# Will this change to a Trainium2 kernel pass its check?

The kernel runs 3 model parts in a row (unet, mamba780, pythia1b) on the 8 cores of one Trainium2 chip. It is written with Tile and Bass and kept as a source tree under src/, which a build step joins into one file. The check builds it, runs it in the instruction-level simulator with the race detector on, and compares the outputs with a reference. The source before the change passes.

## The change

~~~diff
--- a/src/common/exchange.py
+++ b/src/common/exchange.py
@@ -14,11 +14,15 @@
     def straight(piece, a, b):
         to_all(k, buf[:, 0:8, a:b], wide[:, a:b], "R p t -> S p R t", arrival(k, n, piece), local)
     k.pool.wait_ge(sem, value - 1)
+    if n == 2:
+        probe(k, "g2")
     straight("A", 0, cut)
     k.pool.wait_ge(sem, value)
     for h in range(2):
         to_all(k, buf[:, 8 + h, 0:width], fold[h : 32 * js : 2, :], "R (j c) t -> S (R c) (j t)", arrival(k, n, "F"), local, j=js)
     straight("B", cut, width)
+    if n == 2:
+        probe_wait(k, "g2")
 def engines(rank):
     mask = get_cc_xor_peer_info(rank, rank).peer_dma_mask
     return [e for e in range(16) if mask >> e & 1]
@@ -47,6 +51,25 @@
         r = arm.logical % CORES
         if r:
             k.pool.wait_ge(k.sem("p2p"), calls * len(engines(r)))
+            k.pool.wait_ge(k.sem("in.x"), 35)
+        else:
+            k.pool.nop()
+DBG = {"g2": [("in.x", 32), ("in.g", 16), ("in.v1", 32), ("in.v", 256), ("in.grp", 1), ("in.pe", 3), ("in.dv", 9)],
+       "p24": [("un.qa", 2), ("un.qd", 3), ("un.cv", 4), ("un.res", 2), ("un.sc", 6), ("un.mx", 12), ("un.st", 10)],
+       "po": [("mc.ac", 5), ("mc.pe", 5), ("mc.dv", 6), ("md.ac", 7), ("md.dv", 9), ("md.pe", 1), ("mf.pe", 5)]}
+def probe(k, name):
+    for arm in k.pool.switch_core_id(n=128):
+        r = arm.logical % CORES
+        if r == 0:
+            k.pool.nop()
+            continue
+        peer = get_cc_xor_peer_info(arm.logical, r)
+        k.pool.remote_sem_update(k.sem(DBG[name][r - 1][0]), k.sem("in.x"), peer.peer_pid, peer.peer_routing_id, 1 << engines(r)[0])
+def probe_wait(k, name):
+    for arm in k.pool.switch_core_id(n=128):
+        if arm.logical % CORES == 0:
+            for r in range(1, CORES):
+                k.pool.wait_ge(k.sem(DBG[name][r - 1][0]), DBG[name][r - 1][1] + 1)
         else:
             k.pool.nop()
 
--- a/src/mamba/output.py
+++ b/src/mamba/output.py
@@ -1,4 +1,4 @@
-from src.common.exchange import to_all
+from src.common.exchange import probe, probe_wait, to_all
 from src.common.kernel import ALU, AXIS, BF
 from src.common.roots import by_act
 from src.common.stream import RING, TURN, ring
@@ -39,8 +39,10 @@
     p.wait_ge(k.sem("mg.sq"), 1)
     to_all(k, s["ssg24"][:].unsqueeze(2), s["ssq"][128 - LAST : 128, 2:3], "R p i -> S p R i", here, sent)
     p.wait_ge(k.sem("mo.p24"), 1)
+    probe(k, "p24")
     for n in range(3):
         to_all(k, s["r24"][:, :, 512 * n : 512 * n + 512], s["p24"][32 * n : 32 * n + LAST, :], "R (h a) c -> S (R a) h c", here, sent, h=2)
+    probe_wait(k, "p24")
 def sum24(k, bank):
     s, pe, v, dv = k.sb, k.pe, k.dve, k.sem("mo.dv24")
     bank_s = bank[:, 12 * LAST : 13 * LAST]
--- a/src/pythia/output.py
+++ b/src/pythia/output.py
@@ -1,4 +1,4 @@
-from src.common.exchange import deal, to_all
+from src.common.exchange import deal, probe, probe_wait, to_all
 from src.common.kernel import ALU, AXIS
 from src.common.stream import RING, TURN, ring
 from src.common.turn import columns, turn
@@ -31,7 +31,9 @@
     v.wait_ge(k.sem("po.pe"), 1)
     v.tensor_copy(s["po"][:].rearrange("p c t -> p (c t)"), bank[:, 0 : TOK * CHUNKS]).then_inc(dv, 1)
     p.wait_ge(dv, 3)
+    probe(k, "po")
     deal(k, s["rv"][:], s["po"][:].rearrange("p c t -> p (c t)"), "R p (S f) -> S p R f", k.sem("po.r"), k.sem("mg.l"))
+    probe_wait(k, "po")
 def reduce_dve(k):
     s, v, dv = k.sb, k.dve, k.sem("po.dv")
     v.wait_ge(k.sem("po.r"), 16)
~~~

## Review

The diff adds probe and probe_wait to src/common/exchange.py; probe raises semaphores such as in.x, in.g and mc.ac on core 0 from other cores, and probe_wait waits for them there. What do the whole of to_all, deal, arrival and the function around the p2p wait look like before the change?

~~~text
$ cat -n src/common/exchange.py | sed -n '1,75p'
1	from concourse.replica_groups import get_cc_xor_peer_info
2	from src.common.kernel import CORES
3	PIECES = 64
4	def to_all(k, dst, src, pattern, arrived, local, **sizes):
5	    return k.pool.remote_dma_broadcast_einops(dst, src, remote_sem=arrived, local_sem=local, repeat=pattern, sizes=sizes or None)
6	def deal(k, dst, src, pattern, arrived, local):
7	    return k.pool.remote_dma_broadcast_einops(dst, src, remote_sem=arrived, local_sem=local, rearrange=pattern)
8	def arrival(k, n, piece):
9	    return k.sem(f"ag{n % 2}{piece}")
10	def gather160(k, n, buf, wide, fold, cut, sem, value):
11	    width = wide.shape[1]
12	    js = width // 128
13	    local = k.sem(f"agl{n}")
14	    def straight(piece, a, b):
15	        to_all(k, buf[:, 0:8, a:b], wide[:, a:b], "R p t -> S p R t", arrival(k, n, piece), local)
16	    k.pool.wait_ge(sem, value - 1)
17	    straight("A", 0, cut)
18	    k.pool.wait_ge(sem, value)
19	    for h in range(2):
20	        to_all(k, buf[:, 8 + h, 0:width], fold[h : 32 * js : 2, :], "R (j c) t -> S (R c) (j t)", arrival(k, n, "F"), local, j=js)
21	    straight("B", cut, width)
22	def engines(rank):
23	    mask = get_cc_xor_peer_info(rank, rank).peer_dma_mask
24	    return [e for e in range(16) if mask >> e & 1]
25	GAIN = sum(len(engines(r)) for r in range(1, CORES))
26	def to_rank0(k, moves, sem):
27	    for arm in k.pool.switch_core_id(n=128):
28	        r = arm.logical % CORES
29	        if r == 0:
30	            k.pool.nop()
31	            continue
32	        peer = get_cc_xor_peer_info(arm.logical, r)
33	        assert peer.peer_dma_mask == sum(1 << e for e in engines(r))
34	        todo = moves(r)
35	        for i, (dst, src) in enumerate(todo):
36	            mask = sum(1 << e for e in engines(r)[i :: len(todo)])
37	            k.pool.remote_dma(dst, src, k.sem(sem), k.sem("p2p"), peer.peer_pid, peer.peer_routing_id, mask)
38	def on_rank0_wait(k, sem, value, ready):
39	    for arm in k.pool.switch_core_id(n=128):
40	        if arm.logical % CORES == 0:
41	            k.pool.wait_ge(k.sem(sem), value)
42	        else:
43	            k.pool.nop()
44	    k.pool.nop().then_inc(k.sem(ready), 1)
45	def sends_done(k, calls):
46	    for arm in k.pool.switch_core_id(n=128):
47	        r = arm.logical % CORES
48	        if r:
49	            k.pool.wait_ge(k.sem("p2p"), calls * len(engines(r)))
50	        else:
51	            k.pool.nop()
~~~

Those lines show to_all, deal, arrival and sends_done without any probe; sends_done waits only on p2p. The diff makes in.x the local semaphore of each probe and raises six other in. semaphores on core 0. Where in src is each in. semaphore incremented or waited for?

~~~text
$ grep -rnE '"in\.(x|g|v1|v|grp|pe|dv)"|sem\(f|"in\."' src
src/mamba/rows.py:38:    return k.sem(f"mr.e{WHO[x]}"), WHO[: x + 1].count(WHO[x])
src/mamba/rows.py:59:        deal(k, k.sb["rb"][:, BLOCKS[j], part], src[:, part], "R (S a) c -> S (R a) c", k.sem(f"mr.r{j}"), k.sem("mr.l"))
src/mamba/rows.py:62:    for wait in ((k.sem(f"mr.r{j}"), 48), *waits):
src/mamba/rows.py:77:        k.act.dma_start(out=dst, in_=src).then_inc(k.sem(f"mo.own{j}"), 16)
src/schedule.py:12:    (eng or k.sp).wait_ge(k.sem(f"agl{n}"), PIECES)
src/schedule.py:197:        k.pool.wait_ge(k.sem(f"mo.own{j}"), 48)
src/schedule.py:201:        k.pool.wait_ge(k.sem(f"agl{n}"), PIECES)
src/common/arena.py:33:            fin = k.sem(f"{name}.{e}")
src/common/stream.py:4:    return k.sem(f"w{i % RING}")
src/common/exchange.py:9:    return k.sem(f"ag{n % 2}{piece}")
src/common/exchange.py:13:    local = k.sem(f"agl{n}")
src/unet/conv.py:36:        a.wait_ge(k.sem(f"agl{n - 1}"), PIECES)
src/unet/conv.py:46:    v.wait_ge(k.sem("in.pe"), 1)
src/unet/conv.py:47:    k.pe.wait_ge(k.sem("in.grp"), 1)
src/unet/conv.py:62:    v.wait_ge(k.sem("in.dv"), 9)
src/unet/load.py:11:    s, ins, ld = k.sb, k.ins, k.sem("in.x")
src/unet/load.py:16:    k.sp.dma_start(out=s["groups_f"][:], in_=table[:, 128:640]).then_inc(k.sem("in.g"), 16)
src/unet/load.py:18:        k.act.dma_start(out=s["vrow"][i : i + 1, :], in_=ins[f"unet_{name}"].unsqueeze(0)).then_inc(k.sem("in.v1"), 16)
src/unet/load.py:21:    k.act.wait_ge(k.sem("in.g"), 16)
src/unet/load.py:22:    k.act.copy(s["groups"][:], s["groups_f"][:]).then_inc(k.sem("in.grp"), 1)
src/unet/load.py:24:    s, ins, lv = k.sb, k.ins, k.sem("in.v")
src/unet/load.py:43:    ld, dv, tp = k.sem("in.x"), k.sem("in.dv"), k.sem("in.pe")
src/unet/load.py:58:    s, v, pe, dv, tp = k.sb, k.dve, k.pe, k.sem("in.dv"), k.sem("in.pe")
src/unet/load.py:60:    v.wait_ge(k.sem("in.v1"), 32)
src/unet/load.py:68:    s, v, pe, dv, tp = k.sb, k.dve, k.pe, k.sem("in.dv"), k.sem("in.pe")
src/unet/load.py:70:    v.wait_ge(k.sem("in.v"), 16 * (NV - 2 + 8))
src/unet/qkv.py:36:    a.wait_ge(k.sem("in.dv"), 9)
~~~

The diff also uses the un., mc., md. and mf. names in its table DBG. Where is each of these fourteen semaphores incremented or waited for in src?

~~~text
$ grep -rnE '"(un\.(qa|qd|cv|res|sc|mx|st)|mc\.(ac|pe|dv)|md\.(ac|dv|pe)|mf\.pe)"' src
src/mamba/decay.py:5:    s, v, a, dv, ac = k.sb, k.dve, k.act, k.sem("md.dv"), k.sem("md.ac")
src/mamba/decay.py:29:    s, pe, v, a, dv, ac = k.sb, k.pe, k.dve, k.act, k.sem("md.dv"), k.sem("md.ac")
src/mamba/decay.py:32:    pe.matmul(bank[:, 18:36], s["ones_f"][:], s["da"][:]).then_inc(k.sem("md.pe"), 1)
src/mamba/decay.py:33:    v.wait_ge(k.sem("md.pe"), 1)
src/mamba/decay.py:43:    s, pe, a, fp, fa = k.sb, k.pe, k.act, k.sem("mf.pe"), k.sem("mf.ac")
src/mamba/decay.py:46:        pe.wait_ge(k.sem("md.dv"), 9)
src/mamba/conv.py:8:    k.dve.memset(k.sb["uS"][:, :, 0:LEFT], 0.0).then_inc(k.sem("mc.dv"), 1)
src/mamba/conv.py:13:    v.tensor_tensor(k.sb["uS"][:, x, LEFT : LEFT + 384], k.ps[1 + x][:, 0:384], k.sb["Rb"][:], ALU.mult).then_inc(k.sem("mc.dv"), 1)
src/mamba/conv.py:16:    pe.wait_ge(k.sem("mc.dv"), 2 + PLACE[x])
src/mamba/conv.py:20:    mm.then_inc(k.sem("mc.pe"), 1)
src/mamba/conv.py:24:    a.wait_ge(k.sem("mc.pe"), 1 + x)
src/mamba/conv.py:25:    a.activation(out, k.ps[1 + x][:, 0:384], ACT.Silu).then_inc(k.sem("mc.ac"), 1)
src/mamba/ssd.py:9:    pe.wait_ge(k.sem("mc.ac"), 2)
src/mamba/ssd.py:24:    pe.wait_ge(k.sem("mc.ac"), 5)
src/mamba/ssd.py:42:    v.wait_ge(k.sem("md.ac"), 7)
src/unet/conv.py:9:    pe, cv = k.pe, k.sem("un.cv")
src/unet/conv.py:60:    vec, v, cv = k.sb["vec"], k.dve, k.sem("un.cv")
src/unet/conv.py:72:    s, vec, v, cv, dv = k.sb, k.sb["vec"], k.dve, k.sem("un.cv"), k.sem("un.res")
src/unet/attention.py:12:        pe.wait_ge(k.sem("un.qa"), 1)
src/unet/attention.py:13:        pe.wait_ge(k.sem("un.qd"), 1)
src/unet/attention.py:15:        pe.wait_ge(k.sem("un.qa"), 2)
src/unet/attention.py:16:        pe.wait_ge(k.sem("un.qd"), 2)
src/unet/attention.py:18:        pe.wait_ge(k.sem("un.mx"), 2 * t - 2)
src/unet/attention.py:22:    pe.matmul(hi[:], q[64:128, at : at + 128], key[64:128, :]).then_inc(k.sem("un.sc"), 1)
src/unet/attention.py:25:    v.wait_ge(k.sem("un.sc"), t + 1)
src/unet/attention.py:28:        v.tensor_reduce(k.sb["negm"][:, head, col : col + 1], k.ps[bank][:], AXIS.X, ALU.max, negate=True).then_inc(k.sem("un.mx"), 1)
src/unet/attention.py:35:    k.pe.wait_ge(k.sem("un.mx"), value)
src/unet/attention.py:38:    mm.then_inc(k.sem("un.st"), 1)
src/unet/attention.py:47:        pe.wait_ge(k.sem("un.qa"), 2)
src/unet/attention.py:48:        pe.wait_ge(k.sem("un.qd"), 2)
src/unet/attention.py:50:        pe.wait_ge(k.sem("un.qd"), 3)
src/unet/attention.py:56:    mm.then_inc(k.sem("un.st"), 1)
src/unet/attention.py:58:        a.wait_ge(k.sem("un.st"), 5)
src/unet/attention.py:60:    a.wait_ge(k.sem("un.st"), 2 + rt if rt < 3 else 6)
src/unet/attention.py:71:    mm.then_inc(k.sem("un.st"), 1)
src/unet/attention.py:72:    a.wait_ge(k.sem("un.st"), 7 + pair)
src/unet/attention.py:79:        k.pe.wait_ge(k.sem("un.mx"), 12)
src/unet/attention.py:86:        mm.then_inc(k.sem("un.st"), 1)
src/unet/attention.py:94:    mm.then_inc(k.sem("un.st"), 1)
src/unet/attention.py:99:    a.wait_ge(k.sem("un.st"), 9 + i)
(43 lines in all)
~~~

All seven in. semaphores are named in src/unet/load.py, and the listing of un., mc., md. and mf. uses was printed up to 40 of 43 lines. The order of the engine programs decides which counts are final when another core's probe lands. How do the first 80 lines of src/schedule.py order these uses?

~~~text
$ cat -n src/schedule.py | sed -n '1,80p'
1	from concourse import mybir
2	from src.common import arena, stream
3	from src.common.exchange import GAIN, PIECES, arrival, on_rank0_wait, sends_done
4	from src.common.kernel import BF
5	from src.common.warm import warm
6	from src.common.tables import EXP, GELU, SILU, SQRT, load_table
7	from src.mamba import conv as m_conv, decay, gate, norm, output as m_output, plan as mamba, prep, proj, rows, ssd
8	from src.pythia import attention as p_attention, ffn, norm as p_norm, output as p_output, plan as pythia, prep as p_prep, qkv as p_qkv
9	from src.unet import attention, conv, load, output, plan as unet
10	from src.unet.config import TAPS
11	def after_gather(k, n, eng=None):
12	    (eng or k.sp).wait_ge(k.sem(f"agl{n}"), PIECES)
13	def unet_layer(k):
14	    load.dmas(k)
15	    stream.issue(k, unet.L_C1, unet.taps(k, 1, TAPS[:2]))
16	    q, key = unet.query_key(k, "q"), unet.query_key(k, "k")
17	    load.turn(k)
18	    prep.columns_begin(k)
19	    rows.squares_begin(k)
20	    prep.masks(k)
21	    conv.block1(k)
22	    load.late_dmas(k)
23	    k.act.wait_ge(arrival(k, 0, "B"), 16)
24	    prep.dmas(k)
25	    warm(k, 22, k.ps[7])
26	    conv.convolve1(k)
27	    after_gather(k, 0)
28	    stream.issue(k, unet.L_C2, unet.taps(k, 2, TAPS) + q[:1])
29	    conv.block2(k)
30	    after_gather(k, 1)
31	    stream.issue(k, unet.L_K, key[:1] + q[1:] + key[1:])
32	    after_gather(k, 1, k.act)
33	    stream.issue_by(k.act, k.sem("w.v"), unet.value(k))
34	    stream.issue_by(k.act, k.sem("w.o"), unet.out(k))
35	    warm(k, 20, k.ps[0])
36	    conv.convolve2(k)
37	    after_gather(k, 1, k.pool)
38	    stream.issue_by(k.pool, k.sem("w.qkv"), pythia.attention(k, "q"))
39	    conv.block3(k)
40	    after_gather(k, 2)
41	    stream.issue(k, mamba.L_U, mamba.loads(k))
42	    stream.issue(k, pythia.L_KP, pythia.early(k))
43	    stream.issue(k, mamba.L_O, mamba.output_loads(k))
44	    after_gather(k, 2, k.pool)
45	    stream.issue_by(k.pool, k.sem("w.dt"), mamba.dt_loads(k))
46	    prep.columns(k, k.ps[7])
47	    prep.diagonals(k)
48	    warm(k, 18, k.ps[5])
49	    attention.run(k, p_prep.dmas)
50	    conv.send(k, 3, "gB")
51	    prep.gains(k)
52	    k.pe.wait_ge(k.sem("un.h"), 8)
53	    warm(k, 14, k.ps[5])
54	    output.project(k)
55	    p_prep.columns(k, k.ps[5])
56	    p_prep.keys(k, (k.ps[0], k.ps[1]), k.ps[7])
57	def mamba_stream(k, y0):
58	    after_gather(k, 4)
59	    stream.issue(k, pythia.L_VP, pythia.values(k) + pythia.up(k, 0) + pythia.up(k, 1))
60	    output.own_rows(k, y0)
61	    k.sp.wait_ge(k.sem("mj.pe"), 8)
62	    stream.issue(k, pythia.L_DN0, pythia.down(k, 0))
63	def mamba_layer(k, y0):
64	    b = k.ps
65	    k.pe.wait_ge(k.sem("pk.ac"), 6)
66	    output.turn_rows(k)
67	    norm.squares(k)
68	    proj.first(k, (b[3], b[1], b[2]))
69	    proj.dt(k, b[0])
70	    norm.sums(k, b[7])
71	    proj.channels(k, b[4], 128)
72	    decay.steps(k, b[0])
73	    proj.channels(k, b[5], 256)
74	    decay.cumulate(k, b[0])
75	    decay.fades(k, 0, b[7])
76	    norm.spread(k, b[6])
77	    m_conv.pad(k)
78	    decay.fades(k, 1, b[0])
79	    for x in (2, 0, 1, 3, 4):
80	        m_conv.scale(k, x)
~~~

Lines 197 and 201 of src/schedule.py, in its later part, hold waits on k.pool. In which order does the later part place the po send and sends_done?

~~~text
$ cat -n src/schedule.py | sed -n '145,222p'
145	    b = k.ps
146	    k.sp.wait_ge(k.sem("mo.xp"), 1)
147	    k.sp.wait_ge(k.sem("mo.l"), 64)
148	    stream.issue(k, pythia.L_PO, pythia.out(k) + pythia.down(k, 1))
149	    m_output.sum24(k, b[6])
150	    rows.partial_send(k, 0)
151	    rows.partial_pe(k, 5, b[1], (k.sem("mg.t"), 3))
152	    rows.copy(k, 5, b[1])
153	    rows.partial_send(k, 1)
154	    p_norm.mean(k, b[6][:, 312:336])
155	    rows.partial_pe(k, 6, b[2], (k.sem("mg.t"), 4))
156	    rows.copy(k, 6, b[2])
157	    rows.squares_scale(k)
158	    p_norm.variance(k, b[6][:, 336:360])
159	    load_table(k, EXP)
160	    rows.partial_pe(k, 7, b[7], rows.copied(k, 0))
161	    rows.partial_pe(k, 8, b[5], rows.copied(k, 1))
162	    p_norm.affine(k, 0, "ha")
163	    p_norm.affine(k, 1, "hm")
164	    p_output.begin(k)
165	    k.pe.wait_ge(*rows.copied(k, 2))
166	    for i, out in enumerate((b[4][:, 0:48], b[4][:, 48:96], b[6][:, 0:48])):
167	        p_qkv.project(k, i, out)
168	    rows.copy(k, 7, b[7])
169	    rows.copy(k, 8, b[5])
170	    rows.partial_send(k, 2)
171	    k.pe.wait_ge(*rows.copied(k, 3))
172	    p_qkv.finish(k, b[4][:, 0:96], b[6][:, 0:48], b[0])
173	    k.pe.wait_ge(*rows.copied(k, 5))
174	    p_attention.scores(k, b[3], b[1])
175	    p_attention.softmax(k, b[1])
176	    ffn.up(k, b[0], range(0, 4))
177	    k.pe.wait_ge(k.sem("pq.dv"), 3)
178	    p_attention.turn(k, b[3], b[4])
179	    p_attention.mix(k, b[6])
180	    ffn.up(k, b[0], range(4, 8))
181	    load_table(k, GELU)
182	    ffn.gelu(k, b[0])
183	    p_output.partial(k, b[1])
184	    p_output.send(k, b[1])
185	    on_rank0_wait(k, "un.rows", GAIN, "y0.ok")
186	def last_rows(k, y1):
187	    b = k.ps
188	    rows.finish(k, 0, b[2], rows.copied(k, 8))
189	    rows.send(k, y1[0], 0)
190	    rows.finish(k, 1, b[5])
191	    rows.send(k, y1[1], 1)
192	    rows.finish(k, 2, b[7])
193	    p_output.reduce_dve(k)
194	    rows.send(k, y1[2], 2)
195	    p_output.rows(k, b[0])
196	    for j in range(3):
197	        k.pool.wait_ge(k.sem(f"mo.own{j}"), 48)
198	        on_rank0_wait(k, f"mo.rows{j}", GAIN, f"y1.{j}")
199	    k.pool.wait_ge(k.sem("po.y"), 16)
200	    for n in range(5):
201	        k.pool.wait_ge(k.sem(f"agl{n}"), PIECES)
202	    k.pool.wait_ge(k.sem("mg.l"), 16 * 6)
203	    k.pool.wait_ge(k.sem("mr.l"), 16 * 9)
204	    sends_done(k, 4)
205	def store(k, out, dram):
206	    with k.tc.If(k.rank(k.sp) == 0):
207	        k.nc.sync.dma_start(out=out, in_=dram)
208	def run(k):
209	    arena.place(k, unet.PLAN)
210	    arena.place(k, mamba.PLAN)
211	    arena.place(k, pythia.PLAN)
212	    arena.banks(k)
213	    y0 = k.nc.dram_tensor("y0_rows", [512, 1280], BF)
214	    y1 = [k.nc.dram_tensor(f"y1_rows{j}", [128, 1536], BF) for j in range(3)]
215	    with arena.section(k, "unet"):
216	        unet_layer(k)
217	    with arena.section(k, "mamba", [("y0.ok", [y0]), *((f"y1.{j}", [y1[j]]) for j in range(3))]):
218	        mamba_stream(k, y0)
219	        mamba_layer(k, y0)
220	        pythia_layer(k)
221	        last_rows(k, y1)
222	        k.sp.wait_ge(*stream.loaded(k, pythia.L_DN1))
~~~

In lines 1 to 80 the unet program precedes the mamba one, and p_output.send (line 184) follows m_output.sum24 (line 149); the lines between 80 and 145 are unread. The table has md.ac 7, md.dv 9, md.pe 1 and mf.pe 5. Do the increments in src/mamba/decay.py add up to these?

~~~text
$ cat -n src/mamba/decay.py | sed -n '1,62p'
1	from src.common.kernel import ACT, ALU
2	def blocks(ap):
3	    return ap.rearrange("p (c h) -> p c h", c=3)
4	def steps(k, bank):
5	    s, v, a, dv, ac = k.sb, k.dve, k.act, k.sem("md.dv"), k.sem("md.ac")
6	    a.wait_ge(k.sem("mp.dv"), 5)
7	    a.activation(s["na"][:], s["b18"][:, 6:12], ACT.Exp).then_inc(ac, 1)
8	    v.wait_ge(k.sem("mj.pe"), 6)
9	    v.wait_ge(k.sem("mn.pool"), 1)
10	    v.tensor_tensor(blocks(s["dx"][:]), blocks(bank[:, 0:18]), s["rst"][:].unsqueeze(2).to_broadcast([128, 3, 6]), ALU.mult).then_inc(dv, 1)
11	    v.wait_ge(dv, 1)
12	    v.tensor_tensor(blocks(s["dx"][:]), blocks(s["dx"][:]), s["b18"][:, 0:6].unsqueeze(1).to_broadcast([128, 3, 6]), ALU.add).then_inc(dv, 1)
13	    a.wait_ge(dv, 2)
14	    a.activation(s["dl"][:], s["dx"][:], ACT.Abs).then_inc(ac, 1)
15	    a.wait_ge(ac, 2)
16	    a.activation(s["dl"][:], s["dl"][:], ACT.Exp, scale=-1.0).then_inc(ac, 1)
17	    a.wait_ge(ac, 3)
18	    a.activation(s["dl"][:], s["dl"][:], ACT.Ln, bias=1.0).then_inc(ac, 1)
19	    v.wait_ge(ac, 4)
20	    v.scalar_tensor_tensor(s["dt"][:], s["dx"][:], 0.0, s["dl"][:], ALU.max, ALU.add).then_inc(dv, 1)
21	    v.wait_ge(dv, 3)
22	    na = s["na"][:].unsqueeze(1).to_broadcast([128, 3, 6])
23	    v.scalar_tensor_tensor(blocks(s["da"][:]), blocks(s["dt"][:]), -1.0, na, ALU.mult, ALU.mult).then_inc(dv, 1)
24	    v.wait_ge(dv, 4)
25	    v.tensor_copy(s["dah"][:], s["da"][:]).then_inc(dv, 1)
26	    v.wait_ge(dv, 5)
27	    v.tensor_tensor(s["dal"][:], s["da"][:], s["dah"][:], ALU.subtract).then_inc(dv, 1)
28	def cumulate(k, bank):
29	    s, pe, v, a, dv, ac = k.sb, k.pe, k.dve, k.act, k.sem("md.dv"), k.sem("md.ac")
30	    pe.wait_ge(dv, 4)
31	    pe.matmul(bank[:, 0:18], s["tri"][:], s["da"][:])
32	    pe.matmul(bank[:, 18:36], s["ones_f"][:], s["da"][:]).then_inc(k.sem("md.pe"), 1)
33	    v.wait_ge(k.sem("md.pe"), 1)
34	    v.tensor_scalar(s["nrl"][:], bank[:, 0:18], -1.0, None, ALU.mult).then_inc(dv, 1)
35	    v.tensor_copy(s["tot"][:], bank[:, 18:36]).then_inc(dv, 1)
36	    v.wait_ge(dv, 8)
37	    v.tensor_tensor(s["de"][:], s["tot"][:], s["nrl"][:], ALU.add).then_inc(dv, 1)
38	    a.wait_ge(dv, 9)
39	    a.activation(s["er"][:], s["nrl"][:], ACT.Exp, scale=-1.0).then_inc(ac, 1)
40	    a.activation(s["de"][:], s["de"][:], ACT.Exp).then_inc(ac, 1)
41	    a.activation(s["et"][:], s["tot"][:], ACT.Exp).then_inc(ac, 1)
42	def fades(k, g, bank):
43	    s, pe, a, fp, fa = k.sb, k.pe, k.act, k.sem("mf.pe"), k.sem("mf.ac")
44	    n = 4 if g < 4 else 2
45	    if g == 0:
46	        pe.wait_ge(k.sem("md.dv"), 9)
47	    elif g >= 2:
48	        pe.wait_ge(fa, 4 * (g - 1))
49	    pe.matmul(bank[:, 0 : 128 * n], s["eye_bf"][:], s["mask4"][:, 0 : 128 * n], start=True, stop=False)
50	    for i in range(n):
51	        q = 4 * g + i
52	        for term in ("dah", "dal"):
53	            mm = pe.matmul(bank[:, 128 * i : 128 * i + 128], s[term][:, q : q + 1].to_broadcast([128, 128]), s["tri_bf"][:], start=False,
54	                           stop=(i == n - 1 and term == "dal"))
55	    mm.then_inc(fp, 1)
56	    a.wait_ge(fp, g + 1)
57	    for i in range(n):
58	        q = 4 * g + i
59	        a.activation(s["E"][:, q], bank[:, 128 * i : 128 * i + 128], ACT.Exp, bias=s["nrl"][:, q : q + 1]).then_inc(fa, 1)
~~~

src/unet/load.py holds the increments of the in. semaphores that the g2 row of DBG uses, at 32, 16, 32, 256, 1, 3 and 9, and in.x is also the local semaphore of each probe. Do the sums in this file match?

~~~text
$ cat -n src/unet/load.py | sed -n '1,80p'
1	from concourse import bass
2	from src.common.kernel import ALU, BF
3	from src.common.stream import issue_by
4	from src.common.turn import columns, turn as turn_blocks
5	from src.common.tables import SILU, load_table
6	from src.common.consts import first_table
7	from src.unet.config import S1, TAPS, TIME, VECTORS, ZERO
8	from src.unet.plan import taps
9	NV = len(VECTORS)
10	def dmas(k):
11	    s, ins, ld = k.sb, k.ins, k.sem("in.x")
12	    table = k.nc.inline_tensor(first_table(), name="first_table")
13	    k.act.dma_start(out=s["eye"][:], in_=table[:, 0:128]).then_inc(ld, 16)
14	    k.pool.remote_dma_hostgen_rebase()
15	    k.sp.dma_start(out=s["xt"][:], in_=ins["unet_x"].rearrange("(i p) c -> p i c", p=128)).then_inc(ld, 16)
16	    k.sp.dma_start(out=s["groups_f"][:], in_=table[:, 128:640]).then_inc(k.sem("in.g"), 16)
17	    for i, name in enumerate(VECTORS[:2]):
18	        k.act.dma_start(out=s["vrow"][i : i + 1, :], in_=ins[f"unet_{name}"].unsqueeze(0)).then_inc(k.sem("in.v1"), 16)
19	    load_table(k, SILU)
20	    issue_by(k.act, k.sem("w.c1"), taps(k, 1, TAPS[2:])[0])
21	    k.act.wait_ge(k.sem("in.g"), 16)
22	    k.act.copy(s["groups"][:], s["groups_f"][:]).then_inc(k.sem("in.grp"), 1)
23	def late_dmas(k):
24	    s, ins, lv = k.sb, k.ins, k.sem("in.v")
25	    for i, name in enumerate(VECTORS[2:], 2):
26	        row = ins[f"unet_{name}"]
27	        row = row if name == "time" else row.unsqueeze(0)
28	        k.act.dma_start(out=s["vrow"][i : i + 1, :], in_=row).then_inc(lv, 16)
29	    odd = k.rank(k.act) % 2
30	    for i, x in enumerate("qk"):
31	        row = ins[f"unet_b_{x}"].unsqueeze(0)
32	        k.act.dma_start(out=s["brow"][2 * i : 2 * i + 1, :], in_=row[:, bass.ds(odd * 192, 128)]).then_inc(lv, 16)
33	        for half in (0, 64):
34	            k.act.dma_start(out=s["brow"][2 * i + 1 : 2 * i + 2, half : half + 64], in_=row[:, 128:192]).then_inc(lv, 16)
35	    row = ins["unet_b_v"].unsqueeze(0)
36	    k.act.dma_start(out=s["brv"][:, 0:128], in_=row[:, bass.ds(odd * 192, 128)]).then_inc(lv, 16)
37	    k.act.dma_start(out=s["brv"][:, 128:160], in_=row[:, bass.ds(odd * 32 + 128, 32)]).then_inc(lv, 16)
38	def four(k, n):
39	    src = k.sb["vrow"][0:n, 128:160].unsqueeze(1).to_broadcast([n, 4, 32])
40	    return k.dve.tensor_copy(k.sb["vrow4"][0:n].rearrange("p (j c) -> p j c", j=4), src)
41	def turn(k):
42	    s, v, pe = k.sb, k.dve, k.pe
43	    ld, dv, tp = k.sem("in.x"), k.sem("in.dv"), k.sem("in.pe")
44	    v.memset(s["ones_bf"][:], 1.0)
45	    v.memset(s["inv64"][:], 1.0 / 64)
46	    v.memset(s["neghalf"][:], -0.5)
47	    v.memset(s["warm"][:], 0.0)
48	    v.memset(s["vec"][:, ZERO, :], 0.0)
49	    v.wait_ge(ld, 32)
50	    v.tensor_copy(s["eye_bf"][:], s["eye"][:]).then_inc(dv, 1)
51	    wide, fold, eye = k.ps[0][:].bitcast(BF), k.ps[1][:].bitcast(BF), s["eye_bf"]
52	    pe.wait_ge(dv, 1)
53	    turn_blocks(k, [(dst, s["xt"][:, i, 0:128]) for i, dst in enumerate(columns(wide, 4))])
54	    for i in range(4):
55	        mm = pe.transpose(fold[32 * i : 32 * i + 32, 0:128], s["xt"][:, i, 128:160], eye[:], tile_position=(0, 32 * i))
56	    mm.then_inc(tp, 1)
57	def first_vectors(k):
58	    s, v, pe, dv, tp = k.sb, k.dve, k.pe, k.sem("in.dv"), k.sem("in.pe")
59	    cols = k.ps[2][:].bitcast(BF)
60	    v.wait_ge(k.sem("in.v1"), 32)
61	    four(k, 2).then_inc(dv, 1)
62	    pe.wait_ge(dv, 2)
63	    turn_blocks(k, [(cols[:, 0:2], s["vrow"][0:2, 0:128]), (cols[:, 16:18], s["vrow4"][0:2])]).then_inc(tp, 1)
64	    v.wait_ge(tp, 2)
65	    for tile in range(2):
66	        v.tensor_copy(s["vec"][:, 0:2, tile], cols[:, 16 * tile : 16 * tile + 2]).then_inc(dv, 1)
67	def vectors(k):
68	    s, v, pe, dv, tp = k.sb, k.dve, k.pe, k.sem("in.dv"), k.sem("in.pe")
69	    cols = k.ps[2][:].bitcast(BF)
70	    v.wait_ge(k.sem("in.v"), 16 * (NV - 2 + 8))
71	    four(k, NV).then_inc(dv, 1)
72	    pe.wait_ge(dv, 5)
73	    turn_blocks(k, [(cols[:, 0:NV], s["vrow"][0:NV, 0:128]), (cols[:, 16 : 16 + NV], s["vrow4"][0:NV]), (cols[:, 32:36], s["brow"][:])])
74	    pe.matmul(k.ps[3][:, 0:160], s["ones_bf"][0:1, :], s["brv"][:]).then_inc(tp, 1)
75	    v.wait_ge(tp, 3)
76	    for tile in range(2):
77	        v.tensor_copy(s["vec"][:, 2:NV, tile], cols[:, 16 * tile + 2 : 16 * tile + NV]).then_inc(dv, 1)
78	    v.tensor_copy(s["bcol"][:], cols[:, 32:36])
79	    v.tensor_copy(s["bvb"][:], k.ps[3][:, 0:160]).then_inc(dv, 1)
80	    v.wait_ge(dv, 8)
~~~

Line 67 of src/schedule.py calls norm.squares and the p24 send waits for mo.p24, with the middle of the program unread. What do lines 81 to 144 of src/schedule.py place between the decay work and the p24 send?

~~~text
$ cat -n src/schedule.py | sed -n '80,145p'
80	        m_conv.scale(k, x)
81	    decay.fades(k, 2, b[7])
82	    m_conv.taps(k, 0)
83	    decay.fades(k, 3, b[0])
84	    m_conv.taps(k, 1)
85	    decay.fades(k, 4, b[7])
86	    proj.gate(k, b[6], 2, "mn.dv", 2)
87	    gate.copy_z(k, 2, b[6])
88	    k.pool.wait_ge(k.sem("mj.pe"), 6)
89	    rows.residual(k)
90	    output.send_rows(k, y0)
91	    stream.issue_by(k.pool, k.sem("w.qkv"), pythia.attention(k, "kv"))
92	    rows.repeat(k)
93	    for x in (2, 3, 4):
94	        m_conv.taps(k, x)
95	    load_table(k, SILU)
96	    for x in range(5):
97	        m_conv.activate(k, x)
98	    ssd.link(k, b[7])
99	    proj.gate(k, b[6], 1, "mg.z", 1)
100	    gate.copy_z(k, 1, b[6])
101	    ssd.turn(k)
102	    ssd.values(k)
103	    k.pe.wait_ge(k.sem("mf.ac"), 16)
104	    proj.gate(k, b[6], 0, "mg.z", 2)
105	    gate.copy_z(k, 0, b[6])
106	    gate.silu(k, 2)
107	    k.pe.wait_ge(k.sem("mf.ac"), 18)
108	    ssd.states(k, b[7], b[0])
109	    for c in (1, 0):
110	        gate.silu(k, c)
111	    ssd.inside(k, 2, b[4])
112	    rows.spread(k, 0, b[1])
113	    rows.spread(k, 1, b[2])
114	    ssd.carried(k, 2, b[7])
115	    gate.gate(k, 2, b[4])
116	    ssd.inside(k, 1, b[5])
117	    ssd.carried_pe(k, 1, b[0])
118	    ssd.inside(k, 0, b[3])
119	    rows.spread(k, 2, b[1], (k.sem("mr.rx"), 1))
120	    gate.turn(k, 2, b[6])
121	    ssd.carried_dve(k, 1, b[0])
122	    m_output.partial24(k, b[7])
123	    k.pe.wait_ge(k.sem("mg.t"), 2)
124	    k.pe.wait_ge(k.sem("ms.dv"), 13)
125	    m_output.residual_rows(k, b[4], b[6])
126	    gate.gate(k, 1, b[5])
127	    rows.partial_pe(k, 0, b[7], (k.sem("mo.p24"), 1))
128	    rows.partial_pe(k, 1, b[5], (k.sem("mg.dv"), 2))
129	    p_prep.gains(k)
130	    rows.copy(k, 0, b[7])
131	    rows.copy(k, 1, b[5])
132	    m_output.residual_turn(k, b[0])
133	    gate.turn(k, 1, b[1])
134	    gate.gate(k, 0, b[3])
135	    rows.partial_pe(k, 2, b[4], (k.sem("mo.x"), 3))
136	    gate.turn(k, 0, b[2])
137	    rows.copy(k, 2, b[4])
138	    rows.squares_send(k)
139	    rows.partial_pe(k, 3, b[0], (k.sem("mo.x"), 4))
140	    rows.copy(k, 3, b[0])
141	    load_table(k, SQRT)
142	    rows.partial_pe(k, 4, b[3], (k.sem("mg.out"), 3))
143	    rows.copy(k, 4, b[3])
144	def pythia_layer(k):
145	    b = k.ps
~~~

Lines 7 to 55 of decay.py give md.ac 7, md.dv 9, md.pe 1 and, with fades 0 to 4, mf.pe 5, all before the p24 send in schedule.py. The un. row is unresolved: un.st has waits up to 9 plus i. Which un.sc, un.mx and un.st increments stand in lines 8 to 87 of src/unet/attention.py?

~~~text
$ cat -n src/unet/attention.py | sed -n '8,87p'
8	    pe, s = k.pe, k.sb
9	    lo, hi = (k.ps[b] for b in RING[t % 2])
10	    q, key, at = (s["q0"], s["k0"], 128 * t) if t < 4 else (s["qs"], s["ks"], 128 * (t - 4))
11	    if t == 0:
12	        pe.wait_ge(k.sem("un.qa"), 1)
13	        pe.wait_ge(k.sem("un.qd"), 1)
14	    elif t == 4:
15	        pe.wait_ge(k.sem("un.qa"), 2)
16	        pe.wait_ge(k.sem("un.qd"), 2)
17	    if t >= 2:
18	        pe.wait_ge(k.sem("un.mx"), 2 * t - 2)
19	    if t == 5:
20	        pe.wait_ge(k.sem("un.ex"), 1)
21	    pe.matmul(lo[:], q[0:64, at : at + 128], key[0:64, :])
22	    pe.matmul(hi[:], q[64:128, at : at + 128], key[64:128, :]).then_inc(k.sem("un.sc"), 1)
23	def maximum(k, t):
24	    v = k.dve
25	    v.wait_ge(k.sem("un.sc"), t + 1)
26	    for i, bank in enumerate(RING[t % 2]):
27	        head, col = (i, t) if t < 4 else (2, t - 4 + 2 * i)
28	        v.tensor_reduce(k.sb["negm"][:, head, col : col + 1], k.ps[bank][:], AXIS.X, ALU.max, negate=True).then_inc(k.sem("un.mx"), 1)
29	def spread(k, bank, base, head, cols):
30	    for i, col in enumerate(cols):
31	        lhs = k.sb["negm"][:, head, col : col + 1].to_broadcast([128, 64])
32	        mm = k.pe.matmul(bank[base : base + 64, 128 * i : 128 * i + 128], lhs, k.sb["eye_bf"][:], tile_position=(0, base))
33	    return mm
34	def minus_max(k, bank, rows, value):
35	    k.pe.wait_ge(k.sem("un.mx"), value)
36	    for base, head, cols in rows:
37	        mm = spread(k, bank, base, head, cols)
38	    mm.then_inc(k.sem("un.st"), 1)
39	def scores_t(k, bank, cols, base, key, q, mrow):
40	    rows = slice(base, base + 64)
41	    k.pe.matmul(bank[:, cols], key[rows], q[rows], start=True, stop=False)
42	    return k.pe.matmul(bank[:, cols], k.sb["inv64"][rows], mrow[rows], start=False, stop=True)
43	def own(k, rt):
44	    pe, a, s, ex = k.pe, k.act, k.sb, k.sem("un.ex")
45	    if rt == 0:
46	        pe.wait_ge(ex, 1)
47	        pe.wait_ge(k.sem("un.qa"), 2)
48	        pe.wait_ge(k.sem("un.qd"), 2)
49	    elif rt == 1:
50	        pe.wait_ge(k.sem("un.qd"), 3)
51	    else:
52	        pe.wait_ge(ex, 2 * rt - 1)
53	    r = slice(128 * rt, 128 * rt + 128)
54	    for i, b in enumerate(TURNED[rt % 2]):
55	        mm = scores_t(k, k.ps[b], slice(0, 512), 64 * i, s["k0"][:, r], s["q0"][:], s["mrow"][:])
56	    mm.then_inc(k.sem("un.st"), 1)
57	    if rt == 3:
58	        a.wait_ge(k.sem("un.st"), 5)
59	        a.copy(s["mrowc"][:], k.ps[6][:, 0:256]).then_inc(ex, 1)
60	    a.wait_ge(k.sem("un.st"), 2 + rt if rt < 3 else 6)
61	    for i, b in enumerate(TURNED[rt % 2]):
62	        a.activation(s["pt"][:, i, rt], k.ps[b][:], ACT.Exp).then_inc(ex, 1)
63	def shared(k, pair):
64	    pe, a, s, ex = k.pe, k.act, k.sb, k.sem("un.ex")
65	    pe.wait_ge(ex, 8 if pair == 0 else 10)
66	    for rt in range(2):
67	        for half in range(2):
68	            r = slice(256 * pair + 128 * rt, 256 * pair + 128 * rt + 128)
69	            bank, cols = k.ps[TURNED[pair][half]], slice(256 * rt, 256 * rt + 256)
70	            mm = scores_t(k, bank, cols, 64 * half, s["ks"][:, r], s["qs"][:], s["mrowc"][:])
71	    mm.then_inc(k.sem("un.st"), 1)
72	    a.wait_ge(k.sem("un.st"), 7 + pair)
73	    for half in range(2):
74	        src = k.ps[TURNED[pair][half]][:].rearrange("p (r t) -> p r t", r=2)
75	        a.activation(s["ptc"][:, 2 * pair : 2 * pair + 2, 256 * half : 256 * half + 256], src, ACT.Exp).then_inc(ex, 1)
76	def mix_own(k, rt):
77	    k.pe.wait_ge(k.sem("un.ex"), 2 * rt + 3 if rt < 3 else 10)
78	    if rt == 0:
79	        k.pe.wait_ge(k.sem("un.mx"), 12)
80	    for bank in (0, 1):
81	        for head in range(2):
82	            val = k.sb["ones_bf"][:, 0:64] if bank else k.sb["v0"][:, rt, 64 * head : 64 * head + 64]
83	            mm = k.pe.matmul(k.ps[bank][64 * head : 64 * head + 64, :], val, k.sb["pt"][:, head, rt], start=(rt == 0), stop=(rt == 3),
84	                             tile_position=(0, 64 * head))
85	    if rt == 3:
86	        mm.then_inc(k.sem("un.st"), 1)
87	def mix_shared(k):
~~~

Waits in attention.py reach un.st 9 + i (line 99), un.qd 3 and un.mx 12, and lines 38, 56, 71 and 86 are increments of un.st; the full sum also needs line 94, in mix_shared, whose body was not shown here. schedule.py also calls norm.squares and norm.spread. Which waits and increments stand in src/mamba/norm.py?

~~~text
$ grep -rnE . src/mamba/norm.py
1:from src.common.exchange import arrival
2:from src.common.kernel import ACT, ALU
3:from src.common.roots import by_pool
4:from src.mamba.config import CH, CHUNKS, EPS
5:GATHER = 4
6:SPLIT = (("mn.sqd", range(0, 6)), ("mn.sqa", range(6, 10)))
7:def squares(k):
8:    y, sq = k.sb["yT"], k.sb["sq"]
9:    for eng in (k.dve, k.act):
10:        for piece, value in (("A", 48), ("F", 96), ("B", 48)):
11:            eng.wait_ge(arrival(k, GATHER, piece), value)
12:    for ch in SPLIT[0][1]:
13:        k.dve.tensor_tensor(sq[:, ch], y[:, ch], y[:, ch], ALU.mult).then_inc(k.sem("mn.sqd"), 1)
14:    for ch in SPLIT[1][1]:
15:        k.act.activation(sq[:, ch], y[:, ch], ACT.Square).then_inc(k.sem("mn.sqa"), 1)
16:def sums(k, bank):
17:    s, pe, v, tp, dv = k.sb, k.pe, k.dve, k.sem("mn.pe"), k.sem("mn.dv")
18:    for name, chunks in SPLIT:
19:        pe.wait_ge(k.sem(name), len(chunks))
20:    for i in range(3):
21:        for ch in range(CHUNKS):
22:            mm = pe.matmul(bank[:, i : i + 1], s["sq"][:, ch, 128 * i : 128 * i + 128], s["wcol"][:, ch : ch + 1], start=(ch == 0), stop=(ch == 9))
23:    mm.then_inc(tp, 1)
24:    v.wait_ge(tp, 1)
25:    v.tensor_scalar(s["rst"][:], bank[:, 0:3], 1.0 / CH, EPS, ALU.mult, ALU.add).then_inc(dv, 1)
26:    k.pool.wait_ge(dv, 1)
27:    by_pool(k, s["rst"][:]).then_inc(k.sem("mn.pool"), 1)
28:def spread(k, bank):
29:    s, pe, tp = k.sb, k.pe, k.sem("mn.pe")
30:    pe.wait_ge(k.sem("mn.pool"), 1)
31:    for i in range(3):
32:        mm = pe.matmul(bank[:, 128 * i : 128 * i + 128], s["rst"][:, i : i + 1].to_broadcast([128, 128]), s["eye"][:])
33:    mm.then_inc(tp, 1)
34:    k.dve.wait_ge(tp, 2)
35:    k.dve.tensor_copy(s["Rb"][:], bank[:, 0:384]).then_inc(k.sem("mn.dv"), 1)
~~~

In norm.py lines 9 to 11 the DVE and ACT of each core wait for gather 4 with 48, 96 and 48, so core 0's gather 4 send precedes squares on any core. The g2 probe is earlier. Does src/unet/conv.py place the final in. increments before core 0's gather 1 send, and what do un.cv and un.res reach?

~~~text
$ cat -n src/unet/conv.py | sed -n '1,80p'
1	from src.common.exchange import PIECES, arrival, gather160
2	from src.common.groupnorm import DVE_STEPS, combine, moments, moments_both
3	from src.common.kernel import ACT, ALU, BF
4	from src.common.stream import loaded
5	from src.unet.config import B1, B2, BA, CHUNKS, CUT, G1, G2, GA, POS, S1, S2, TAPS, ZERO
6	from src.unet import load
7	from src.unet.plan import L_C1, L_C2
8	def convolve(k, c, w, ready, g, wide, fold, between=None):
9	    pe, cv = k.pe, k.sem("un.cv")
10	    def taps(chunks, a, b, begin, end):
11	        for n, j in enumerate(TAPS):
12	            lo, hi = max(a, 1 - j), min(b, POS + 1 - j)
13	            pe.wait_ge(*ready[n])
14	            for ch in chunks:
15	                mm = pe.matmul(wide[:, lo:hi], w[:, ch, j, 0:128], g[:, ch, lo + j - 1 : hi + j - 1], start=(begin and n + ch == 0),
16	                               stop=(end and n == 2 and ch == 7), skip_group_check=True)
17	        return mm
18	    pe.wait_ge(arrival(k, c, "A"), 16)
19	    taps(range(8), 0, CUT - 1, True, False)
20	    pe.wait_ge(arrival(k, c, "F"), 32)
21	    taps((8, 9), 0, POS, False, False)
22	    pe.wait_ge(arrival(k, c, "B"), 16)
23	    taps(range(8), CUT - 1, POS, False, True).then_inc(cv, 1)
24	    if between:
25	        between(k)
26	    for n, j in enumerate(TAPS):
27	        for ch in range(CHUNKS):
28	            for q in range(4):
29	                lo, hi = max(128 * q, 1 - j), min(128 * q + 128, POS + 1 - j)
30	                mm = pe.matmul(fold[32 * q : 32 * q + 32, lo - 128 * q : hi - 128 * q], w[:, ch, j, 128:160], g[:, ch, lo + j - 1 : hi + j - 1],
31	                               start=(n + ch == 0), stop=(n == 2 and ch == CHUNKS - 1), tile_position=(0, 32 * q))
32	    mm.then_inc(cv, 1)
33	def activate(k, n, src0, src1, func):
34	    s, a, h = k.sb, k.act, k.sem("un.h")
35	    if n:
36	        a.wait_ge(k.sem(f"agl{n - 1}"), PIECES)
37	    a.wait_ge(k.sem("gn.dv"), DVE_STEPS * n + 19)
38	    a.activation(s["h0"][:], src0, func, bias=s["gn_bi"][:, 0:1], scale=s["gn_sc"][:, 0:1]).then_inc(h, 1)
39	    a.wait_ge(k.sem("gn.dv"), DVE_STEPS * n + 20)
40	    a.activation(s["h1"][:], src1, func, bias=s["gn_bi"][:, 1:2], scale=s["gn_sc"][:, 1:2]).then_inc(h, 1)
41	def send(k, n, buf):
42	    gather160(k, n, k.sb[buf], k.sb["h0"][:], k.sb["h1"], CUT, k.sem("un.h"), 2 * n + 2)
43	def block1(k):
44	    s, vec, v, a = k.sb, k.sb["vec"], k.dve, k.act
45	    wide, fold = k.ps[0][:].bitcast(BF)[:, 0:512], k.ps[1][:].bitcast(BF)[:, 0:128]
46	    v.wait_ge(k.sem("in.pe"), 1)
47	    k.pe.wait_ge(k.sem("in.grp"), 1)
48	    moments_both(k, 0, wide, fold)
49	    load.first_vectors(k)
50	    combine(k, 0, vec[:, G1], vec[:, B1], vec[:, ZERO])
51	    a.wait_ge(k.sem("gn.dv"), 2)
52	    a.copy(s["x0"][:], wide)
53	    a.copy(s["x1"][:], fold)
54	    activate(k, 0, wide, fold, ACT.Silu)
55	    send(k, 0, "gA")
56	def convolve1(k):
57	    ready = [loaded(k, L_C1), loaded(k, L_C1 + 1), (k.sem("w.c1"), 48)]
58	    convolve(k, 0, k.sb["wc1"], ready, k.sb["gA"], k.ps[4], k.ps[5], load.vectors)
59	def block2(k):
60	    vec, v, cv = k.sb["vec"], k.dve, k.sem("un.cv")
61	    wide, fold = k.ps[4][:], k.ps[5][:, 0:128]
62	    v.wait_ge(k.sem("in.dv"), 9)
63	    for a, src in enumerate((wide, fold)):
64	        v.wait_ge(cv, 1 + a)
65	        moments(k, 1, a, src, vec[:, S1])
66	    combine(k, 1, vec[:, G2], vec[:, B2], vec[:, S1])
67	    activate(k, 1, wide, fold, ACT.Silu)
68	    send(k, 1, "gB")
69	def convolve2(k):
70	    convolve(k, 1, k.sb["wc2"], [loaded(k, L_C2 + n) for n in range(3)], k.sb["gB"], k.ps[2], k.ps[3])
71	def block3(k):
72	    s, vec, v, cv, dv = k.sb, k.sb["vec"], k.dve, k.sem("un.cv"), k.sem("un.res")
73	    v.wait_ge(k.sem("un.h"), 2)
74	    for a, (out, bank, x) in enumerate((("xn0", k.ps[2][:], "x0"), ("xn1", k.ps[3][:, 0:128], "x1"))):
75	        v.wait_ge(cv, 3 + a)
76	        v.scalar_tensor_tensor(s[out][:], bank, vec[:, S2, a : a + 1], s[x][:], ALU.add, ALU.add).then_inc(dv, 1)
77	        v.wait_ge(dv, 1 + a)
78	        moments(k, 2, a, s[out][:], vec[:, ZERO])
79	    combine(k, 2, vec[:, GA], vec[:, BA], vec[:, ZERO])
80	    activate(k, 2, s["xn0"][:], s["xn1"][:], ACT.Identity)
~~~

Conv.py line 62 makes core 0's DVE wait for in.dv 9 before gather 1, and PE takes all three gather 1 pieces before block3, so the g2 probe comes later; un.cv reaches 4 and un.res 2. Does src describe what remote_sem_update adds to its remote and its local semaphore?

~~~text
$ grep -rnE 'remote_sem_update|sem_update_only|semaphore race|Semaphore race|semaphore_race' src
(nothing)
~~~

The last grep printed nothing, so it did not show how remote_sem_update counts; its effect of one per masked engine, like p2p in sends_done, stays likely. The gathers likely order the probes after the counts that were read. Does the changed kernel pass the check?

## Verdict

1. The change adds three one-engine semaphore updates from each core r to core 0, waits for them on core 0's pool, and a wait for in.x 35 at the end.
2. g2 row: load.py gives in.x 32, in.g 16, in.v1 32, in.grp 1, in.pe 3. Core 0's DVE waits for in.v at load.py 70 and in.dv 9 at conv.py 62, before its gather 1 send. PE takes gather 1 (conv.py 18 to 22) before block3 raises un.h for the probe. At gather 2, increments from other cores come after core 0's local ones, so they cannot stand in for them.
3. p24 row: norm.py 9 to 11 wait for gather 4 from the cores, and core 0 waits on the un. counts before it, on un.cv and un.res in conv.py and on the other five in attention.py. un.cv is 4 and un.res 2 from conv.py; un.st 10 fits the waits of attention.py, though line 94 was only grepped.
4. po row: decay.py gives md.ac 7, md.dv 9, md.pe 1, mf.pe 5; the mc. greps give 5, 5, 6. They precede partial24; that po on other cores needs core 0's p24 is likely, as m_output was not read.
5. Deadlock: cores 1 to 7 probe before the sends that follow at each site, and core 0 waits after its own sends there, so no cycle shows. in.x is 32 + 3 = 35 if the local update adds one.
6. Open: the update's count and the detector's rule were not read. The weightiest risk, a semaphore race on reused names, likely comes out ordered.

Forecast: passes.

## The check

~~~text
tile_stack_unet_mamba780_pythia1b.py: 39 modules, 1893 lines
Relative error of output 0 in the simulator: 2.766e-03
Relative error of output 1 in the simulator: 4.697e-03
Relative error of output 2 in the simulator: 5.477e-03
1 passed
~~~

## What the pass rests on

The check passed, so the likely answer of the review held, though the output does not say how the semaphore updates count. The patch moves just the g2 probe from gather 2 to gather 0, ahead of core 0's gather 1 send. Does the g2 row rely on gather 1 to order the remote increments after core 0's own?

At gather 2 the probe of core r follows un.h of block3, hence gather 1 from core 0, which follows core 0's wait for in.dv 9 at src/unet/conv.py line 62 and the final in.v and in.pe increments before it. At gather 0 the probe follows only core r's own block1. Nothing then orders the remote increment of in.dv, in.v or in.pe with core 0's waits, for instance load.py lines 70, 72 and 75, so a foreign increment can meet a wait early.

~~~diff
--- a/src/common/exchange.py
+++ b/src/common/exchange.py
@@ -14,7 +14,7 @@
     def straight(piece, a, b):
         to_all(k, buf[:, 0:8, a:b], wide[:, a:b], "R p t -> S p R t", arrival(k, n, piece), local)
     k.pool.wait_ge(sem, value - 1)
-    if n == 2:
+    if n == 0:
         probe(k, "g2")
     straight("A", 0, cut)
     k.pool.wait_ge(sem, value)
~~~

The build should pass and the simulator should stop with SemaphoreRace on one of core 0's in. semaphores, likely in.dv, in.v or in.pe, since the remote increment is unordered with core 0's waits.

~~~text
tile_stack_unet_mamba780_pythia1b.py: 39 modules, 1893 lines
E   concourse.bass_interp.WorkerRaceCondition: Worker process crashed during simulation: 1 (exit code 1)
E   Worker 1 raised bass_rust.SemaphoreRace: core 6 (I-361) increments semaphore 109:in_pe from 2 to 3 and is ordered neither after DVE (I-304)'s wait for it >= 1 nor after PE (I-292) (incremented it to 1), which that wait counted: on hardware it may land first and be what that wait saw instead.
1 failed
~~~

## Why

In src/common/exchange.py another core's g2 probe stands at gather 2, after its pool waited for un.h 5, raised in block3. Block3 needs the gather 1 pieces, and core 0 sends its own after its DVE waited for in.pe 3 (src/unet/load.py, line 75) and in.dv 9 (src/unet/conv.py, line 62). With just the probe moved to gather 0, the detector reported a SemaphoreRace: core 6 increments in_pe, ordered neither after DVE's wait for at least 1 nor after PE's increment. The runs do not isolate the p24 and po probes or the other g2 semaphores, nor try a probe at gather 1.

In these runs, core 0's in.pe raised no report where no other core incremented it or where that increment followed core 0's gather 1 send, and raced when the probe stood at gather 0.

Read before the verdict: src/common/exchange.py:1-75, src/schedule.py:1-80, src/schedule.py:145-222, src/mamba/decay.py:1-62, src/unet/load.py:1-80, src/schedule.py:80-145, src/unet/attention.py:8-87, src/unet/conv.py:1-80.
